# Will this change to a Trainium2 kernel pass its check?

The kernel runs 3 model parts in a row (mamba780, stable3, mt5d) on the 8 cores of one Trainium2 chip. It is written with Tile and Bass and kept as a source tree under src/, which a build step joins into one file. The check builds it, runs it in the instruction-level simulator with the race detector on, and compares the outputs with a reference. The source before the change passes.

## The change

~~~diff
--- a/src/common/consts.py
+++ b/src/common/consts.py
@@ -2,6 +2,7 @@
 from src.common.types import ALU, BF, F32, P
 EPS = (1e-5, 1e-6)
 class Consts:
+    LN_EXP = "natural_log_exp_and_others"
     def __init__(self, core):
         nc, keep = core.nc, core.arena.region("keep")
         self.keep = keep
--- a/src/common/exchange.py
+++ b/src/common/exchange.py
@@ -1,16 +1,16 @@
 from src.common.types import CORES
 GROUP = [list(range(CORES))]
 class Gather:
-    def __init__(self, core, *pairs, patterns=None):
+    def __init__(self, core, *pairs, stream=None):
         self.pairs = pairs
         outs = [dst for dst, _, _ in pairs]
-        with core.tc.collective(replica_groups=GROUP, shared_outs=outs, sems=len(pairs)) as cc:
+        with core.tc.collective(replica_groups=GROUP, shared_outs=outs, sems=len(pairs), stream=stream) as cc:
             incs = [
                 cc.remote_dma_broadcast_einops(dst, src, remote_sem=sem, repeat=pattern or "R p f -> S p R f")
                 for (dst, src, pattern), sem in zip(pairs, cc.sems)
             ]
             for (dst, _, _), sem, inc in zip(pairs, cc.sems, incs):
                 cc.wait_inc(sem, inc, acquire=[dst])
-def gather(core, dst, src, pattern=None):
-    Gather(core, (dst, src, pattern))
+def gather(core, dst, src, pattern=None, stream=None):
+    Gather(core, (dst, src, pattern), stream=stream)
 
--- a/src/common/stream.py
+++ b/src/common/stream.py
@@ -1,5 +1,5 @@
 from concourse import bass
-LONGEST = 2048
+LONGEST = 1536
 def rows_by_partition(src, blocks):
     return src.rearrange("(p j) c -> p j c", j=blocks)
 def rows_by_block(src, width):
--- a/src/main.py
+++ b/src/main.py
@@ -29,7 +29,7 @@
 def tile_stack_mamba780_stable3_mt5d_kernel(tc, ins, outs):
     nc = tc.nc
     with tc.sbuf_pool(name="arena", bufs=1) as sbuf, tc.psum_pool(name="banks", bufs=1) as psum:
-        core = Core(tc, ins, outs, Arena(sbuf, psum), pid=nc.partition_id())
+        core = Core(tc, ins, outs, Arena(sbuf, psum))
         core.consts = Consts(core)
         with tc.manual_schedule():
             schedule.run(core)
--- a/src/mamba780/layer.py
+++ b/src/mamba780/layer.py
@@ -3,6 +3,7 @@
 from src.mamba780 import conv, decay, inproj, mix, outproj
 def front(core, w):
     nc = core.nc
+    nc.scalar.preload_act_table_set(core.consts.LN_EXP)
     xg = inproj.transposed_input(core, w)
     r, spread = inproj.row_scale(core, w)
     dt, step = decay.time_steps(core, w, xg, r)
@@ -21,5 +22,7 @@
     nc.scalar.activation(gate[:], gate[:], ACT.Silu)
     link = mix.masked_link(core, w, u2)
     values = mix.weighted_values(core, w, u2, dt)
-    return mix.mix(core, w, u2, fade, link, values, gate, cols)
+    send = mix.mix(core, w, u2, fade, link, values, gate, cols)
+    nc.scalar.preload_act_table_set(core.consts.LN_EXP)
+    return send
 
--- a/src/mamba780/outproj.py
+++ b/src/mamba780/outproj.py
@@ -21,6 +21,6 @@
     nc.vector.scalar_tensor_tensor(y[:], ps[:], r[:], w.x_cols[:], op0=ALU.mult, op1=ALU.add)
     y0 = core.consts.keep.tile([P, CORES, c.COLS], BF, name="y0")
     gather(core, y0[:], y[:])
-    nc.scalar.dma_start(out=core.outs[0][:, :], in_=y0[:].rearrange("p r f -> p (r f)"))
+    nc.gpsimd.dma_start(out=core.outs[0][:, :], in_=y0[:].rearrange("p r f -> p (r f)"))
     return y0
 
--- a/src/mamba780/plan.py
+++ b/src/mamba780/plan.py
@@ -9,6 +9,12 @@
         self.acts = acts
         self.x = acts.tile([P, c.D], BF, name="m_x")
         stream.load(core, self.x[:], ins["mamba780_x"][:, :])
+        w_u = ins["mamba780_w_u"]
+        self.w_u = mw.tile([P, c.KD, c.VAL], BF, name="m_wu")
+        self.w_pg = mw.tile([P, c.KD, c.PG], BF, name="m_wpg")
+        self.w_z = mw.tile([P, c.KD, c.VAL], BF, name="m_wz")
+        stream.load(core, self.w_pg[:], stream.rows_by_partition(w_u[:, c.INNER : c.INNER + c.PG], c.KD))
+        core.pid = nc.partition_id()
         self.g_a = acts.tile([P, c.KD], BF, name="m_ga")
         stream.small(core, self.g_a[:], ins["mamba780_g_a"].rearrange("(p j) -> p j", j=c.KD))
         self.w_dt = mw.tile([P, c.KD, c.HEADS], BF, name="m_wdt")
@@ -28,12 +34,7 @@
         stream.small(core, self.rows[c.UB * c.TAPS :, :], ins["mamba780_g_o"].rearrange("(m p) -> m p", p=P))
         self.x_cols = acts.tile([P, c.COLS], BF, name="m_xcols")
         stream.small(core, self.x_cols[:], stream.columns(ins["mamba780_x"], core, 0, c.COLS, c.COLS), "gpsimd")
-        self.w_u = mw.tile([P, c.KD, c.VAL], BF, name="m_wu")
-        self.w_pg = mw.tile([P, c.KD, c.PG], BF, name="m_wpg")
-        self.w_z = mw.tile([P, c.KD, c.VAL], BF, name="m_wz")
-        w_u = ins["mamba780_w_u"]
         stream.load(core, self.w_u[:], stream.rows_by_partition(stream.columns(w_u, core, 0, c.VAL, c.VAL), c.KD))
-        stream.load(core, self.w_pg[:], stream.rows_by_partition(w_u[:, c.INNER : c.INNER + c.PG], c.KD))
         stream.load(core, self.w_z[:], stream.rows_by_partition(ins["mamba780_w_z"][:, :], c.KD))
         self.w_o = mw.tile([P, CORES * c.VB, c.COLS], BF, name="m_wo")
         stream.load(core, self.w_o[:], stream.rows_by_block(ins["mamba780_w_o"][:, :], P))
--- a/src/mt5d/layer.py
+++ b/src/mt5d/layer.py
@@ -1,10 +1,7 @@
 from src.common.exchange import Gather
 from src.common.types import BF, CORES, F32, P
-from src.mt5d import attention, mlp, norm, output, selfattn
+from src.mt5d import attention, mlp, norm, output
 from src.mt5d import config as c
-def self_half(core, w, x2, mask, q):
-    h, x = norm.first(core, w, x2)
-    return selfattn.run(core, w, h, x, mask, q)
 def cross_half(core, w, x, keys, values, q):
     h = norm.columns(core, w, x, 1, 1, "t_hc")
     attention.place_queries(core, q, attention.project_queries(core, h, w.w["cq"], 0, "t_cq"))
--- a/src/mt5d/memory.py
+++ b/src/mt5d/memory.py
@@ -23,6 +23,6 @@
     t = w.mem_side.tile
     every_k = t([P, CORES, c.KD * c.MINE_MEM], BF, name="t_ck")
     every_v = t([c.MINE_MEM, CORES, c.D], BF, name="t_cv")
-    Gather(core, (every_k[:], keys[:].rearrange("p m n -> p (m n)"), None), (every_v[:], values[:], None))
+    Gather(core, (every_k[:], keys[:].rearrange("p m n -> p (m n)"), None), (every_v[:], values[:], None), stream="side")
     return every_k, every_v
 
--- a/src/mt5d/selfattn.py
+++ b/src/mt5d/selfattn.py
@@ -25,9 +25,8 @@
     every = t([c.T, 3, CORES, c.COLS], BF, name="t_qkv")
     gather(core, every[:], own[:], "R p n f -> S p n R f")
     return every[:].rearrange("p n r f -> p n (r f)")
-def run(core, w, h, x, mask, q):
+def run(core, w, rows, x, mask, q):
     nc, t = core.nc, w.acts.tile
-    rows = project(core, w, h)
     banks = [core.arena.bank(5 + i, [P, c.KD, c.T], BF, name=f"t_qktps{i}") for i in range(2)]
     for i in range(2):
         for m in range(c.KD):
--- a/src/schedule.py
+++ b/src/schedule.py
@@ -4,48 +4,61 @@
 from src.mt5d import attention as mt5_attention
 from src.mt5d import layer as mt5
 from src.mt5d import memory as mt5_memory
+from src.mt5d import norm as mt5_norm
 from src.mt5d import plan as mt5_plan
 from src.mt5d import selfattn as mt5_self
 from src.stable3 import keys as stable_keys
 from src.stable3 import norm, oproj, qkv, scores, softmax, tables, values
 from src.stable3 import plan as stable_plan
+CHUNK = 5
 def run(core):
     m = mamba_plan.Weights(core)
     s = stable_plan.Weights(core)
     kt = stable_keys.Transposer(core)
     send = mamba.front(core, m)
     every = mamba_out.exchange(core, m, send)
-    kt.pump(6)
     tab = tables.Tables(core, s)
     y0 = mamba_out.project_out(core, m, every)
-    kt.pump(8)
+    kt.pump(CHUNK)
     cached = stable_plan.Values(core)
     x = oproj.doubled(core, s, y0)
     xn = norm.normalized(core, s, y0)
-    kt.pump(3)
     h = norm.transposed(core, s, xn)
     turned = qkv.queries(core, s, tab, h)
     spread = scores.spread_queries(core, s, tab, turned)
+    kt.pump(CHUNK)
     k = qkv.turn_rows(core, s, qkv.project(core, s, h, "k", 5))
     v = qkv.project(core, s, h, "v", 6)
+    out = stable_plan.Output(core)
     own = qkv.own_scores(core, s, turned, k)
-    out = stable_plan.Output(core)
-    kt.pump(stable_keys.UNITS)
-    sc = scores.cache_scores(core, s, kt, spread)
+    sc = scores.CacheScores(core, s, kt, spread)
+    sc.chunk()
+    sc.chunk()
+    for _ in range(4):
+        kt.pump(CHUNK)
+        sc.chunk()
     t = mt5_plan.Weights(core)
+    p, new = softmax.weights(core, s, sc.out, own)
     t.load_qkv()
-    p, new = softmax.weights(core, s, sc, own)
-    mixed = values.mix(core, s, tab, cached, p, new, v)
+    mix = values.Mix(core, s, tab, p, new, v)
+    for i in range(values.CHUNKS):
+        mix.chunk(i, cached)
+        if i:
+            mix.fold(i - 1)
+    mix.fold(values.CHUNKS - 1)
     t.load_memory()
-    x2 = oproj.run(core, s, out, mixed, x)
     for n in ("o", "cq", "co"):
         t.load_square(n)
     t.load_mlp()
+    x2 = oproj.near(core, s, out, mix.out, x)
     mask = mt5_self.causal(core, t)
     q_self, q_cross = (mt5_attention.blank_queries(core, t, n) for n in ("t_qself", "t_qcross"))
+    h, x0 = mt5_norm.first(core, t, x2)
+    rows = mt5_self.project(core, t, h)
+    oproj.far(core, s, out, x, x2)
     keys, vals = mt5_memory.project(core, t)
     keys, vals = mt5_memory.exchange(core, t, keys, vals)
-    xs = mt5.self_half(core, t, x2, mask, q_self)
+    xs = mt5_self.run(core, t, rows, x0, mask, q_self)
     xc = mt5.cross_half(core, t, xs, keys, vals, q_cross)
     mt5.mlp_half(core, t, xc)
 
--- a/src/stable3/oproj.py
+++ b/src/stable3/oproj.py
@@ -7,8 +7,8 @@
     flat = y0[:].rearrange("p r f -> p (r f)")
     width = flat.shape[1]
     x = w.small.tile([c.B, c.D], BF, name="s_x")
-    core.nc.scalar.dma_start(out=x[:, :width], in_=flat[c.FIRST :, :])
-    core.nc.scalar.dma_start(out=x[:, width:], in_=flat[c.FIRST :, : c.D - width])
+    core.nc.gpsimd.dma_start(out=x[:, :width], in_=flat[c.FIRST :, :])
+    core.nc.gpsimd.dma_start(out=x[:, width:], in_=flat[c.FIRST :, : c.D - width])
     return x
 def project(core, w, every, weight, x, first, width, bank, name):
     ps = core.arena.bank(bank, [c.B, width], name=f"s_{name}ps")
@@ -17,16 +17,17 @@
     y = w.late.tile([c.B, width], BF, name=f"s_y{name}")
     core.nc.vector.tensor_tensor(y[:], ps[:], x[:, bass.ds(core.pid * width + first, width)], op=ALU.add)
     return y
-def run(core, w, out, mixed, x):
-    every = w.late.tile([c.E, CORES, c.HEADS * c.B], BF, name="s_every")
+def near(core, w, out, mixed, x):
+    every = w.every = w.late.tile([c.E, CORES, c.HEADS * c.B], BF, name="s_every")
     gather(core, every[:], mixed[:].rearrange("e n b -> e (n b)"))
-    near = project(core, w, every, out.near, x, 0, c.NEAR, 5, "near")
+    own = project(core, w, every, out.near, x, 0, c.NEAR, 5, "near")
     x2 = core.consts.keep.tile([c.B, CORES, c.NEAR], BF, name="x2")
-    gather(core, x2[:], near[:])
-    far = project(core, w, every, out.far, x, c.X2, c.FAR, 6, "far")
+    gather(core, x2[:], own[:])
+    return x2
+def far(core, w, out, x, x2):
+    own = project(core, w, w.every, out.far, x, c.X2, c.FAR, 6, "far")
     rest = w.late.tile([c.B, CORES, c.FAR], BF, name="s_rest")
-    gather(core, rest[:], far[:])
-    core.nc.scalar.dma_start(out=core.outs[1][:, : c.X2], in_=x2[:].rearrange("p r f -> p (r f)"))
-    core.nc.scalar.dma_start(out=core.outs[1][:, c.X2 :], in_=rest[:].rearrange("p r f -> p (r f)"))
-    return x2
+    gather(core, rest[:], own[:], stream="side")
+    core.nc.sync.dma_start(out=core.outs[1][:, : c.X2], in_=x2[:].rearrange("p r f -> p (r f)"))
+    core.nc.sync.dma_start(out=core.outs[1][:, c.X2 :], in_=rest[:].rearrange("p r f -> p (r f)"))
 
--- a/src/stable3/scores.py
+++ b/src/stable3/scores.py
@@ -1,7 +1,8 @@
 from src.common.matmul import BankGroup
-from src.common.types import ACT, ALU, BF, P
+from src.common.types import ACT, ALU, BF, F32, P
 from src.stable3 import config as c
 PAIRS_A_BANK = 16
+PAIRS_A_CHUNK = 8
 def spread_queries(core, w, tables, turned):
     nc = core.nc
     out = w.small.tile([P, len(c.PARTS), c.PAIRS, c.HEADS], BF, name="s_qspread")
@@ -16,24 +17,33 @@
             else:
                 nc.vector.tensor_scalar(out[:, part, :, :], src, mask, None, op0=ALU.mult)
     return out
-def cache_scores(core, w, kt, queries):
-    nc = core.nc
-    out = w.small.tile([P, c.B * c.SLO], name="s_s", dtype=core.consts.ident32[:].dtype)
-    ps = core.arena.bank(5, [P, c.PAIRS, c.COMBOS, c.HEADS], name="s_sps")
-    for bank in range(c.PAIRS // PAIRS_A_BANK):
-        add = BankGroup(nc, PAIRS_A_BANK * c.BLOCKS)
-        for pair in range(bank * PAIRS_A_BANK, (bank + 1) * PAIRS_A_BANK):
+class CacheScores:
+    def __init__(self, core, w, kt, queries):
+        self.core, self.kt, self.queries = core, kt, queries
+        self.out = w.small.tile([P, c.B * c.SLO], F32, name="s_s")
+        self.chunks = 0
+    def chunk(self):
+        pairs = range(self.chunks * PAIRS_A_CHUNK, (self.chunks + 1) * PAIRS_A_CHUNK)
+        bank = pairs[0] // PAIRS_A_BANK
+        if pairs[0] % PAIRS_A_BANK == 0:
+            self.ps = self.core.arena.bank(5 + bank, [P, PAIRS_A_BANK, c.COMBOS, c.HEADS], name=f"s_sps{bank}")
+            self.add = BankGroup(self.core.nc, PAIRS_A_BANK * c.BLOCKS)
+        for pair in pairs:
             for k in range(c.BLOCKS):
                 combos = c.combos(k)
-                add(
-                    ps[:, pair, combos[0] : combos[-1] + 1, :],
-                    kt.block(pair, k),
-                    queries[:, c.FIRST_PART[k] : c.FIRST_PART[k + 1], pair, :],
+                self.add(
+                    self.ps[:, pair % PAIRS_A_BANK, combos[0] : combos[-1] + 1, :],
+                    self.kt.block(pair, k),
+                    self.queries[:, c.FIRST_PART[k] : c.FIRST_PART[k + 1], pair, :],
                 )
-    flat = ps[:].rearrange("p a c n -> p (a c) n")
-    for n in range(c.HEADS):
-        rows = slice(n * c.SHI, (n + 1) * c.SHI)
-        engine = nc.vector.tensor_copy if n % 2 else nc.scalar.copy
-        engine(out[rows, :], flat[rows, :, n])
-    return out
+        self.chunks += 1
+        if pairs[-1] % PAIRS_A_BANK == PAIRS_A_BANK - 1:
+            self._own_heads(bank)
+    def _own_heads(self, bank):
+        nc = self.core.nc
+        flat = self.ps[:].rearrange("p a c n -> p (a c) n")
+        cols = slice(bank * PAIRS_A_BANK * c.COMBOS, (bank + 1) * PAIRS_A_BANK * c.COMBOS)
+        for n in range(c.HEADS):
+            rows = slice(n * c.SHI, (n + 1) * c.SHI)
+            (nc.vector.tensor_copy if n % 2 else nc.scalar.copy)(self.out[rows, cols], flat[rows, :, n])
 
--- a/src/stable3/values.py
+++ b/src/stable3/values.py
@@ -1,45 +1,54 @@
 from src.common.matmul import BankGroup
 from src.common.types import ALU, BF, F32, P
 from src.stable3 import config as c
-PAIRS_A_BANK = 8
-def mix(core, w, tables, values, p, new, v):
-    nc, t, parts = core.nc, w.late.tile, len(c.PARTS)
-    diag = t([c.B, c.HEADS, c.B], BF, name="s_pdiag")
-    for n in range(c.HEADS):
-        nc.vector.tensor_scalar(diag[:, n, :], core.consts.ident[: c.B, : c.B], new[:, n : n + 1], None, op0=ALU.mult)
-    total = core.arena.bank(1, [c.E, c.B, c.HEADS], name="s_lps")
-    add = BankGroup(nc, c.SLO + c.HEADS)
-    by_slo = p[:].rearrange("p (b s) n -> p s b n", s=c.SLO)
-    for s in range(c.SLO):
-        add(total[:], core.consts.ones[:, : c.E], by_slo[:, s, :, :])
-    for n in range(c.HEADS):
-        add(total[:, :, n], core.consts.ones[: c.B, : c.E], diag[:, n, :])
-    folded = core.arena.over("s_qspread", [P, c.PAIRS, parts, c.HEADS], BF, name="s_pv")
-    by_pair = p[:].rearrange("p (a c) n -> p a c n", c=c.COMBOS)
-    for group in range(c.PAIRS // PAIRS_A_BANK):
-        ps = core.arena.bank(2 + group % 3, [P, PAIRS_A_BANK, parts, c.HEADS], name=f"s_pvps{group}")
-        add = BankGroup(nc, PAIRS_A_BANK * c.BLOCKS)
-        pairs = range(group * PAIRS_A_BANK, (group + 1) * PAIRS_A_BANK)
-        for i, pair in enumerate(pairs):
+PAIRS_A_CHUNK = 8
+CHUNKS = c.PAIRS // PAIRS_A_CHUNK
+class Mix:
+    def __init__(self, core, w, tables, p, new, v):
+        nc, t, parts = core.nc, w.late.tile, len(c.PARTS)
+        self.core, self.tables, self.w = core, tables, w
+        self.by_pair = p[:].rearrange("p (a c) n -> p a c n", c=c.COMBOS)
+        diag = t([c.B, c.HEADS, c.B], BF, name="s_pdiag")
+        for n in range(c.HEADS):
+            nc.vector.tensor_scalar(diag[:, n, :], core.consts.ident[: c.B, : c.B], new[:, n : n + 1], None, op0=ALU.mult)
+        total = core.arena.bank(1, [c.E, c.B, c.HEADS], name="s_lps")
+        add = BankGroup(nc, c.SLO + c.HEADS)
+        by_slo = p[:].rearrange("p (b s) n -> p s b n", s=c.SLO)
+        for s in range(c.SLO):
+            add(total[:], core.consts.ones[:, : c.E], by_slo[:, s, :, :])
+        for n in range(c.HEADS):
+            add(total[:, :, n], core.consts.ones[: c.B, : c.E], diag[:, n, :])
+        self.inverse = t([c.E, c.B, c.HEADS], F32, name="s_linv")
+        nc.vector.reciprocal(self.inverse[:], total[:])
+        self.folded = core.arena.over("s_qspread", [P, c.PAIRS, parts, c.HEADS], BF, name="s_pv")
+        self.sums = core.arena.bank(0, [c.E, c.PAIRS, 2, c.HEADS], name="s_ops")
+        self.add = BankGroup(nc, c.HEADS + CHUNKS * parts)
+        by_b = self.sums[:].rearrange("e a b n -> e (a b) n")
+        for n in range(c.HEADS):
+            self.add(by_b[:, :, n], v[:, n, :], diag[:, n, :])
+        self.out = t([c.E, c.HEADS, c.B], BF, name="s_mix")
+    def chunk(self, i, values):
+        core, nc, parts = self.core, self.core.nc, len(c.PARTS)
+        ps = core.arena.bank(2 + i % 3, [P, PAIRS_A_CHUNK, parts, c.HEADS], name=f"s_pvps{i}")
+        add = BankGroup(nc, PAIRS_A_CHUNK * c.BLOCKS)
+        first = i * PAIRS_A_CHUNK
+        pairs = slice(first, first + PAIRS_A_CHUNK)
+        for j in range(PAIRS_A_CHUNK):
             for k in range(c.BLOCKS):
                 combos = c.combos(k)
                 add(
-                    ps[:, i, c.FIRST_PART[k] : c.FIRST_PART[k + 1], :],
-                    values.block(pair, k),
-                    by_pair[:, pair, combos[0] : combos[-1] + 1, :],
+                    ps[:, j, c.FIRST_PART[k] : c.FIRST_PART[k + 1], :],
+                    values.block(first + j, k),
+                    self.by_pair[:, first + j, combos[0] : combos[-1] + 1, :],
                 )
-        mask = tables.holds[:].unsqueeze(1).unsqueeze(3).to_broadcast([P, PAIRS_A_BANK, parts, c.HEADS])
-        nc.vector.tensor_tensor(folded[:, pairs[0] : pairs[-1] + 1, :, :], ps[:], mask, op=ALU.mult)
-    sums = core.arena.bank(0, [c.E, c.PAIRS, 2, c.HEADS], name="s_ops")
-    add = BankGroup(nc, parts + c.HEADS)
-    for part, (k, combo) in enumerate(c.PARTS):
-        add(sums[:, :, combo // c.SLO, :], tables.fold[:, k, :], folded[:, :, part, :])
-    by_b = sums[:].rearrange("e a b n -> e (a b) n")
-    for n in range(c.HEADS):
-        add(by_b[:, :, n], v[:, n, :], diag[:, n, :])
-    inverse = t([c.E, c.B, c.HEADS], F32, name="s_linv")
-    nc.vector.reciprocal(inverse[:], total[:])
-    out = t([c.E, c.HEADS, c.B], BF, name="s_mix")
-    nc.vector.tensor_tensor(out[:].rearrange("e n b -> e b n"), by_b, inverse[:], op=ALU.mult)
-    return out
+        mask = self.tables.holds[:].unsqueeze(1).unsqueeze(3).to_broadcast([P, PAIRS_A_CHUNK, parts, c.HEADS])
+        nc.vector.tensor_tensor(self.folded[:, pairs, :, :], ps[:], mask, op=ALU.mult)
+    def fold(self, i):
+        nc, first = self.core.nc, i * PAIRS_A_CHUNK
+        pairs, bs = slice(first, first + PAIRS_A_CHUNK), slice(2 * first, 2 * (first + PAIRS_A_CHUNK))
+        for part, (k, combo) in enumerate(c.PARTS):
+            self.add(self.sums[:, pairs, combo // c.SLO, :], self.tables.fold[:, k, :], self.folded[:, pairs, part, :])
+        by_b = self.sums[:].rearrange("e a b n -> e (a b) n")
+        dst = self.out[:].rearrange("e n b -> e b n")[:, bs, :]
+        nc.vector.tensor_tensor(dst, by_b[:, bs, :], self.inverse[:, bs, :], op=ALU.mult)
 
~~~

## Review

The change moves the partition id, the weight loads, the queues of several output copies, the collective streams and the chunking of the stable3 cache scores. Which files make up src, and where does the arena lie?

~~~text
$ wc -l src/*
    1 src/NAME
  206 src/build.py
   47 src/common/arena.py
   25 src/common/consts.py
   14 src/common/core.py
   15 src/common/exchange.py
    9 src/common/matmul.py
   15 src/common/norms.py
   15 src/common/softmax.py
   12 src/common/stream.py
    9 src/common/transpose.py
   10 src/common/types.py
   35 src/main.py
   14 src/mamba780/config.py
   22 src/mamba780/conv.py
   34 src/mamba780/decay.py
   42 src/mamba780/inproj.py
   24 src/mamba780/layer.py
   50 src/mamba780/mix.py
   25 src/mamba780/outproj.py
   39 src/mamba780/plan.py
   66 src/mt5d/attention.py
   17 src/mt5d/config.py
   28 src/mt5d/layer.py
   27 src/mt5d/memory.py
   27 src/mt5d/mlp.py
   40 src/mt5d/norm.py
   21 src/mt5d/output.py
   35 src/mt5d/plan.py
   39 src/mt5d/selfattn.py
   50 src/schedule.py
   24 src/stable3/config.py
   28 src/stable3/keys.py
   17 src/stable3/layer.py
   38 src/stable3/norm.py
   31 src/stable3/oproj.py
   67 src/stable3/plan.py
   42 src/stable3/qkv.py
   38 src/stable3/scores.py
   31 src/stable3/softmax.py
   44 src/stable3/tables.py
   44 src/stable3/values.py
 1417 total
~~~

The listing shows 1417 lines in 42 entries, with src/common/arena.py at 47 lines. How does src/common/arena.py place regions, banks and overlays?

~~~text
$ cat -n src/common/arena.py | sed -n '1,47p'
1	from src.common.types import BF, BYTES, F32
2	BANK = 2048
3	SBUF_PLAN = {
4	    "kt": (0, 71_680),
5	    "vc": (71_680, 51_200),
6	    "vlast": (61_440, 10_240),
7	    "l1": (71_680, 51_200),
8	    "wqkv": (122_880, 38_400),
9	    "so": (122_880, 20_480),
10	    "l2b": (143_360, 17_920),
11	    "mw": (161_280, 33_952),
12	    "l2": (161_280, 33_952),
13	    "keep": (195_232, 17_248),
14	    "tw": (0, 61_440),
15	    "tm": (71_680, 51_200),
16	    "l3": (161_280, 33_952),
17	}
18	def size_of(shape, dtype):
19	    need = BYTES[dtype]
20	    for n in shape[1:]:
21	        need *= n
22	    return -(-need // 32) * 32
23	class Region:
24	    def __init__(self, arena, name):
25	        self.arena, self.name = arena, name
26	        self.at, self.size = SBUF_PLAN[name]
27	        self.end = self.at + self.size
28	    def tile(self, shape, dtype=BF, name=None):
29	        need = size_of(shape, dtype)
30	        assert self.at + need <= self.end, f"region {self.name} is full at {name}: {need} > {self.end - self.at}"
31	        offset, self.at = self.at, self.at + need
32	        return self.arena.place(offset, shape, dtype, name)
33	class Arena:
34	    def __init__(self, sbuf, psum):
35	        self.sbuf, self.psum = sbuf, psum
36	        self.places = {}
37	    def region(self, name):
38	        return Region(self, name)
39	    def place(self, offset, shape, dtype, name):
40	        self.places[name] = (offset, size_of(shape, dtype))
41	        return self.sbuf.tile(list(shape), dtype, offset=offset, name=name)
42	    def over(self, old, shape, dtype=BF, name=None):
43	        at, size = self.places[old]
44	        assert size_of(shape, dtype) <= size, f"{name} does not fit over {old}"
45	        return self.place(at, shape, dtype, name)
46	    def bank(self, first, shape, dtype=F32, name=None):
47	        return self.psum.tile(list(shape), dtype, offset=first * BANK, name=name)
~~~

Lines 3 to 17 of src/common/arena.py give fixed byte ranges, and lines 40 to 47 place tiles and banks at explicit offsets. Which regions do the mt5 tiles of src/mt5d/plan.py take, and can one lie over a tile that oproj.far now reads later?

~~~text
$ cat -n src/mt5d/plan.py | sed -n '1,35p'
1	from src.common import stream
2	from src.common.types import BF, CORES, P
3	from src.mt5d import config as c
4	class Weights:
5	    def __init__(self, core):
6	        self.core, ins = core, core.ins
7	        self.region, self.mem_side = core.arena.region("tw"), core.arena.region("tm")
8	        self.acts = core.arena.region("l3")
9	        self.w = {}
10	        self.gains = core.consts.keep.tile([P, 3, c.KD], BF, name="t_gains")
11	        for i, n in enumerate(("g_a", "g_c", "g_m")):
12	            stream.small(core, self.gains[:, i, :], ins["mt5d_" + n].rearrange("(p j) -> p j", j=c.KD), "gpsimd")
13	    def load_qkv(self):
14	        w = self.w["qkv"] = self.region.tile([P, 3, c.KD, c.COLS], BF, name="t_wqkv")
15	        for i, n in enumerate("qkv"):
16	            stream.load(self.core, w[:, i, :, :], stream.rows_by_partition(self.core.ins["mt5d_w_" + n][:, :], c.KD))
17	    def load_memory(self):
18	        self.mem = self.mem_side.tile([c.MINE_MEM, c.D], BF, name="t_mem")
19	        stream.load(self.core, self.mem[:], self.core.ins["mt5d_mem"][:, :])
20	        for n in ("ck", "cv"):
21	            self._square(n, True)
22	    def load_square(self, n):
23	        self._square(n, n == "cq")
24	    def load_mlp(self):
25	        core = self.core
26	        for n in ("gate", "up"):
27	            w = self.w[n] = self.region.tile([P, c.KD, c.HID], BF, name="t_w" + n)
28	            stream.load(core, w[:], stream.rows_by_partition(core.ins["mt5d_w_" + n][:, :], c.KD))
29	        w = self.w["down"] = self.region.tile([P, CORES * c.HB, c.COLS], BF, name="t_wdown")
30	        stream.load(core, w[:], stream.rows_by_block(core.ins["mt5d_w_down"][:, :], P))
31	    def _square(self, n, by_partition):
32	        w = self.w[n] = self.region.tile([P, c.KD, c.D], BF, name="t_w" + n)
33	        src = self.core.ins["mt5d_w_" + n][:, :]
34	        view = stream.rows_by_partition(src, c.KD) if by_partition else stream.rows_by_block(src, P)
35	        stream.load(self.core, w[:], view)
~~~

The change moves oproj.far behind mt5_norm.first and mt5_self.project; the tile s_x of the small region is read there, and l3 covers the same bytes as l2. Which tiles do the stable3 files place, and in which regions and banks?

~~~text
$ grep -rnE '(\.tile\(|\bt\(\[|\.bank\(|\.over\(|\.region\(|small\.tile|late\.tile|mt\()' src/stable3
src/stable3/norm.py:7:    nc, t = core.nc, w.small.tile
src/stable3/norm.py:10:    stats = t([P, pieces, 6], F32, name="s_stats")
src/stable3/norm.py:15:    moments = t([P, 2], F32, name="s_moments")
src/stable3/norm.py:17:    r = t([P, 1], F32, name="s_r")
src/stable3/norm.py:19:    out = t([P, flat.shape[1]], BF, name="s_xn")
src/stable3/norm.py:24:    gains = w.small.tile([P, 2, c.KD], F32, name="s_gains32")
src/stable3/norm.py:26:    h = w.small.tile([P, c.KD, c.B], BF, name="s_h")
src/stable3/norm.py:28:        ps = core.arena.bank(bank, [P, blocks, P], BF, name=f"s_xt{bank}")
src/stable3/values.py:6:    nc, t, parts = core.nc, w.late.tile, len(c.PARTS)
src/stable3/values.py:7:    diag = t([c.B, c.HEADS, c.B], BF, name="s_pdiag")
src/stable3/values.py:10:    total = core.arena.bank(1, [c.E, c.B, c.HEADS], name="s_lps")
src/stable3/values.py:17:    folded = core.arena.over("s_qspread", [P, c.PAIRS, parts, c.HEADS], BF, name="s_pv")
src/stable3/values.py:20:        ps = core.arena.bank(2 + group % 3, [P, PAIRS_A_BANK, parts, c.HEADS], name=f"s_pvps{group}")
src/stable3/values.py:33:    sums = core.arena.bank(0, [c.E, c.PAIRS, 2, c.HEADS], name="s_ops")
src/stable3/values.py:40:    inverse = t([c.E, c.B, c.HEADS], F32, name="s_linv")
src/stable3/values.py:42:    out = t([c.E, c.HEADS, c.B], BF, name="s_mix")
src/stable3/tables.py:8:        grid = small.tile([P, c.BLOCKS, c.COMBOS], F32, name="s_grid")
src/stable3/tables.py:16:        self.holds = small.tile([P, len(c.PARTS)], F32, name="s_holds")
src/stable3/tables.py:20:        self.spread = small.tile([c.E, c.COMBOS, c.E], BF, name="s_spread")
src/stable3/tables.py:22:        self.fold = small.tile([P, c.BLOCKS, c.E], BF, name="s_fold")
src/stable3/tables.py:23:        ps = core.arena.bank(7, [P, c.BLOCKS, c.E], BF, name="s_foldps")
src/stable3/tables.py:32:        shifts = small.tile([c.E, 2, c.E], F32, name="s_shifts")
src/stable3/tables.py:38:        out32 = small.tile([c.E, c.E], F32, name="s_turn32")
src/stable3/tables.py:42:        out = small.tile([c.E, c.E], BF, name="s_turnm")
src/stable3/plan.py:8:        region = core.arena.region("wqkv")
src/stable3/plan.py:9:        small = self.small = core.arena.region("l2")
src/stable3/plan.py:10:        self.late = core.arena.region("l2b")
src/stable3/plan.py:13:            w = self.w[n] = region.tile([P, c.KD, c.COLS], BF, name="s_w" + n)
src/stable3/plan.py:17:        self.gains = small.tile([P, 2, c.KD], BF, name="s_gains")
src/stable3/plan.py:22:        self.turn = small.tile([c.E, 3], BF, name="s_turn")
src/stable3/plan.py:29:        self.angles = small.tile([c.B, 2, c.HALF], BF, name="s_angles")
src/stable3/plan.py:37:        self.core, self.at = core, core.arena.region("kt").at
src/stable3/plan.py:47:        region = core.arena.region("vc")
src/stable3/plan.py:51:                region = core.arena.region("vlast")
src/stable3/plan.py:52:            t = region.tile([P, CHUNK, c.SLO * c.E], BF, name=f"s_v{i}")
src/stable3/plan.py:61:        region = core.arena.region("so")
src/stable3/plan.py:63:        self.near = region.tile([c.E, c.D // c.E, c.NEAR], BF, name="s_wnear")
src/stable3/plan.py:64:        self.far = region.tile([c.E, c.D // c.E, c.FAR], BF, name="s_wfar")
src/stable3/scores.py:7:    out = w.small.tile([P, len(c.PARTS), c.PAIRS, c.HEADS], BF, name="s_qspread")
src/stable3/scores.py:9:        ps = core.arena.bank(2 + k % 3, [P, c.PAIRS, 2, c.HEADS], name=f"s_qsps{k}")
(71 lines in all)
~~~

Which tiles and PSUM banks do the mt5d files place, and with which shapes?

~~~text
$ grep -rnE '(\.tile|\bt\(|\.bank\(|\.over\(|\.region\(|gather\(|Gather\(|def |dma_start)' src/mt5d
src/mt5d/selfattn.py:8:def causal(core, w):
src/mt5d/selfattn.py:9:    nc, t = core.nc, w.acts.tile
src/mt5d/selfattn.py:10:    later = t([c.T, c.T], BF, name="t_later")
src/mt5d/selfattn.py:15:    pick = t([c.T, c.ROWS // c.MINE, c.MINE], BF, name="t_pick")
src/mt5d/selfattn.py:19:def project(core, w, h):
src/mt5d/selfattn.py:20:    nc, t = core.nc, w.acts.tile
src/mt5d/selfattn.py:21:    ps = core.arena.bank(4, [c.T, 3, c.COLS], name="t_qkvps")
src/mt5d/selfattn.py:23:    own = t([c.T, 3, c.COLS], BF, name="t_qkvown")
src/mt5d/selfattn.py:25:    every = t([c.T, 3, CORES, c.COLS], BF, name="t_qkv")
src/mt5d/selfattn.py:26:    gather(core, every[:], own[:], "R p n f -> S p n R f")
src/mt5d/selfattn.py:28:def run(core, w, h, x, mask, q):
src/mt5d/selfattn.py:29:    nc, t = core.nc, w.acts.tile
src/mt5d/selfattn.py:31:    banks = [core.arena.bank(5 + i, [P, c.KD, c.T], BF, name=f"t_qktps{i}") for i in range(2)]
src/mt5d/selfattn.py:36:    keys = t([P, c.KD, c.T], BF, name="t_k")
src/mt5d/norm.py:6:def first(core, w, x2):
src/mt5d/norm.py:7:    nc, t = core.nc, w.acts.tile
src/mt5d/norm.py:9:    total, r = t([c.T, 1], F32, name="t_ss"), t([c.T, 1], F32, name="t_r")
src/mt5d/norm.py:10:    junk = t([c.T, c.D], BF, name="t_junk")
src/mt5d/norm.py:13:    xn = t([c.T, c.D], BF, name="t_xn")
src/mt5d/norm.py:16:    raw = core.arena.bank(2, [P, c.KD, c.T], BF, name="t_xtps")
src/mt5d/norm.py:18:    x = t([P, c.KD, c.MINE], F32, name="t_x0")
src/mt5d/norm.py:20:    scaled = core.arena.bank(3, [P, c.KD, c.T], BF, name="t_xnps")
src/mt5d/norm.py:22:    h = t([P, c.KD, c.T], BF, name="t_h")
src/mt5d/norm.py:25:def gain(w, i, n):
src/mt5d/norm.py:27:def columns(core, w, x, i, bank, name):
src/mt5d/norm.py:28:    nc, t = core.nc, w.acts.tile
src/mt5d/norm.py:29:    squares = t([P, c.KD, c.MINE], F32, name=name + "sq")
src/mt5d/norm.py:31:    ps = core.arena.bank(bank, [P, c.MINE], name=name + "ps")
src/mt5d/norm.py:34:    r = t([P, c.MINE], F32, name=name + "r")
src/mt5d/norm.py:36:    scaled = t([P, c.KD, c.MINE], F32, name=name + "xr")
src/mt5d/norm.py:38:    h = t([P, c.KD, c.MINE], BF, name=name)
src/mt5d/output.py:5:def residual(core, w, every):
src/mt5d/output.py:6:    nc, t = core.nc, w.acts.tile
src/mt5d/output.py:7:    by_block = core.arena.over("t_wcv", [P, c.KD, CORES, c.MINE], F32, name="t_everyxj")
src/mt5d/output.py:9:    ps = core.arena.bank(0, [c.T, c.KD, P], name="t_xps")
src/mt5d/output.py:12:    out = core.arena.over("t_wcq", [c.T, P, c.KD], F32, name="t_xrows")
src/mt5d/output.py:15:def finish(core, w, rows, y):
src/mt5d/output.py:16:    nc, t = core.nc, w.acts.tile
src/mt5d/output.py:17:    every = core.arena.over("t_wck", [c.T, CORES, c.COLS], F32, name="t_everyy")
src/mt5d/output.py:18:    gather(core, every[:], y[:])
(100 lines in all)
~~~

What sizes does src/stable3/config.py give for c.B, c.D, c.PARTS, c.PAIRS and the widths?

~~~text
$ cat -n src/stable3/config.py | sed -n '1,24p'
1	from src.common.types import CORES, P
2	B = 96
3	FIRST = P - B
4	D = 2560
5	HEADS = 32 // CORES
6	E = 80
7	COLS = HEADS * E
8	GROUPS = ((0, 8), (8, 4), (12, 8))
9	KD = 20
10	HALF = 10
11	SLO = 4
12	SHI = 32
13	PAIRS = B // 2
14	BLOCKS = 5
15	COMBOS = 8
16	SCALE = 0.111803399
17	EPS = 1e-6
18	NEAR = 96
19	FAR = 224
20	X2 = CORES * NEAR
21	def combos(k):
22	    return range(P * k // E, (P * k + P - 1) // E + 1)
23	PARTS = [(k, combo) for k in range(BLOCKS) for combo in combos(k)]
24	FIRST_PART = [sum(len(combos(j)) for j in range(k)) for k in range(BLOCKS + 1)]
~~~

src/stable3/config.py gives B 96, D 2560, E 80, BLOCKS 5, COMBOS 8, PAIRS 48. Which l3 tiles does src/mt5d/norm.py place in norm.first, in what order, and which engines write them?

~~~text
$ cat -n src/mt5d/norm.py | sed -n '1,40p'
1	from concourse import bass
2	from src.common import norms
3	from src.common.transpose import transpose_blocks
4	from src.common.types import ALU, BF, F32, P
5	from src.mt5d import config as c
6	def first(core, w, x2):
7	    nc, t = core.nc, w.acts.tile
8	    flat = x2[:].rearrange("p r f -> p (r f)")
9	    total, r = t([c.T, 1], F32, name="t_ss"), t([c.T, 1], F32, name="t_r")
10	    junk = t([c.T, c.D], BF, name="t_junk")
11	    norms.square_sum(core, total[:], flat, junk[:])
12	    norms.inv_root(core, r[:], total[:], c.D, c.EPS)
13	    xn = t([c.T, c.D], BF, name="t_xn")
14	    nc.vector.tensor_scalar(xn[:], flat, r[:], None, op0=ALU.mult)
15	    mine = bass.ds(core.pid * c.MINE, c.MINE)
16	    raw = core.arena.bank(2, [P, c.KD, c.T], BF, name="t_xtps")
17	    transpose_blocks(core, raw, flat, range(c.KD), stride=c.KD)
18	    x = t([P, c.KD, c.MINE], F32, name="t_x0")
19	    nc.vector.tensor_copy(x[:], raw[:, :, mine])
20	    scaled = core.arena.bank(3, [P, c.KD, c.T], BF, name="t_xnps")
21	    transpose_blocks(core, scaled, xn, range(c.KD), stride=c.KD)
22	    h = t([P, c.KD, c.T], BF, name="t_h")
23	    nc.vector.tensor_tensor(h[:], scaled[:], gain(w, 0, c.T), op=ALU.mult)
24	    return h, x
25	def gain(w, i, n):
26	    return w.gains[:, i, :].unsqueeze(2).to_broadcast([P, c.KD, n])
27	def columns(core, w, x, i, bank, name):
28	    nc, t = core.nc, w.acts.tile
29	    squares = t([P, c.KD, c.MINE], F32, name=name + "sq")
30	    nc.vector.tensor_tensor(squares[:], x[:], x[:], op=ALU.mult)
31	    ps = core.arena.bank(bank, [P, c.MINE], name=name + "ps")
32	    for j in range(c.KD):
33	        nc.tensor.matmul(ps[:], lhsT=core.consts.ones32[:], rhs=squares[:, j, :], start=j == 0, stop=j == c.KD - 1)
34	    r = t([P, c.MINE], F32, name=name + "r")
35	    norms.inv_root(core, r[:], ps[:], c.D, c.EPS)
36	    scaled = t([P, c.KD, c.MINE], F32, name=name + "xr")
37	    nc.vector.tensor_tensor(scaled[:], x[:], r[:].unsqueeze(1).to_broadcast([P, c.KD, c.MINE]), op=ALU.mult)
38	    h = t([P, c.KD, c.MINE], BF, name=name)
39	    nc.vector.tensor_tensor(h[:], scaled[:], gain(w, i, c.MINE), op=ALU.mult)
40	    return h
~~~

src/mt5d/norm.py lines 9 to 22 place t_ss, t_r, t_junk, t_xn, t_x0 and t_h, with t_xn written on nc.vector. What values of T, D, MINE, ROWS and KD does src/mt5d/config.py set, which fix the l3 offsets?

~~~text
$ cat -n src/mt5d/config.py | sed -n '1,17p'
1	from src.common.types import CORES, P
2	T = 96
3	MINE = T // CORES
4	D = 768
5	KD = D // P
6	HEADS = 12
7	E = 64
8	GROUPS = 2
9	ROWS = HEADS // GROUPS * MINE
10	MEM = 640
11	MINE_MEM = MEM // CORES
12	HID = 2048 // CORES
13	HB = HID // P
14	COLS = D // CORES
15	SCALE = 0.125
16	EPS = 1e-6
17	MASKED = -1e30
~~~

How large are the tiles of blank_queries in src/mt5d/attention.py, and in which region do they lie?

~~~text
$ cat -n src/mt5d/attention.py | sed -n '1,66p'
1	from src.common.matmul import chain
2	from src.common.softmax import softmax_rows
3	from src.common.transpose import transpose
4	from src.common.types import ALU, BF, F32, P
5	from src.mt5d import config as c
6	WIDE = c.ROWS + 24
7	PT_PER_BANK = 4
8	def blank_queries(core, w, name):
9	    out = w.acts.tile([P, c.GROUPS, 3 * WIDE], BF, name=name)
10	    core.nc.gpsimd.memset(out[:], 0.0)
11	    return out
12	def place_queries(core, out, src):
13	    nc = core.nc
14	    cells = out[:].rearrange("p g (m w) -> p g m w", w=WIDE)
15	    for half in range(2):
16	        rows = slice(half * c.E, (half + 1) * c.E)
17	        part = src[rows, :, :].rearrange("p (g m) q -> p g m q", g=c.GROUPS)
18	        (nc.scalar.copy if half else nc.vector.tensor_copy)(cells[rows, :, :, half * c.MINE : (half + 1) * c.MINE], part)
19	def project_queries(core, h, weight, bank, name):
20	    ps = core.arena.bank(bank, [P, c.KD, c.MINE], name=name + "ps")
21	    for m in range(c.KD):
22	        chain(core.nc, ps[:, m, :], [(weight[:, j, m * P : (m + 1) * P], h[:, j, :]) for j in range(c.KD)])
23	    return ps
24	def attend(core, w, q, keys, values, banks, name, mask=None):
25	    nc, t = core.nc, w.acts.tile
26	    score_bank, tp_bank, out_bank = banks
27	    size, blocks = values[0].shape[0], len(values)
28	    pieces = -(-blocks * size // 512)
29	    width = blocks * size // pieces
30	    ps = core.arena.bank(score_bank, [c.ROWS, c.GROUPS, pieces, 512 if pieces > 1 else width], name=name + "s")
31	    for g in range(c.GROUPS):
32	        for i in range(pieces):
33	            pairs = [(q[:, g, mm * c.ROWS : (mm + 1) * c.ROWS], keys(3 * g + mm, i)) for mm in range(3)]
34	            chain(nc, ps[:, g, i, :width], pairs + ([mask] if mask else []))
35	    p = softmax_rows(core, t, ps[:, :, :, :width], c.SCALE, name)
36	    banks_used = -(-blocks // PT_PER_BANK)
37	    rows = c.GROUPS * c.ROWS
38	    tp = core.arena.bank(tp_bank, [size, banks_used, 1024], BF, name=name + "tp")
39	    pt = t([size, blocks, rows], BF, name=name + "pt")
40	    for k in range(banks_used):
41	        count = min(PT_PER_BANK, blocks - k * PT_PER_BANK)
42	        for i in range(count):
43	            b = k * PT_PER_BANK + i
44	            for g in range(c.GROUPS):
45	                dst = tp[:, k, i * rows + g * c.ROWS : i * rows + (g + 1) * c.ROWS]
46	                transpose(core, dst, p[:, g, b * size : (b + 1) * size])
47	        src = tp[:, k, : count * rows].rearrange("p (b r) -> p b r", r=rows)
48	        (nc.scalar.copy if k else nc.vector.tensor_copy)(pt[:, k * PT_PER_BANK : k * PT_PER_BANK + count, :], src)
49	    ps = core.arena.bank(out_bank, [P, c.KD, 2 * c.MINE], name=name + "o")
50	    for m in range(c.KD):
51	        cols = slice(m * 2 * c.MINE, (m + 1) * 2 * c.MINE)
52	        chain(nc, ps[:, m, :], [(values[b][:, m * P : (m + 1) * P], pt[:, b, cols]) for b in range(blocks)])
53	    out = t([P, c.KD, c.MINE], BF, name=name + "out")
54	    for half in range(2):
55	        rows = slice(half * c.E, (half + 1) * c.E)
56	        (nc.scalar.copy if half else nc.vector.tensor_copy)(out[rows, :, :], ps[rows, :, half * c.MINE : (half + 1) * c.MINE])
57	    return out
58	def add_projection(core, w, x, mixed, weight, bank, name):
59	    nc = core.nc
60	    ps = core.arena.bank(bank, [P, c.KD, c.MINE], name=name + "ps")
61	    for m in range(c.KD):
62	        cols = slice(m, m + c.KD * (P - 1) + 1, c.KD)
63	        chain(nc, ps[:, m, :], [(weight[:, j, cols], mixed[:, j, :]) for j in range(c.KD)])
64	    out = w.acts.tile([P, c.KD, c.MINE], F32, name=name)
65	    nc.vector.tensor_tensor(out[:], ps[:], x[:], op=ALU.add)
66	    return out
~~~

The printed sizes put s_x at l2 + 3616 to 8736 (32-byte rounding) and t_xn at l3 + 4256 to 5792, with t_junk at 2720 to 4256, on one base 161280, so both overlap s_x, which in the new order is still unread by oproj.far when t_xn is written. What do the pages in docs say on manual_schedule, explicit tile offsets and slots that wait on each other?

~~~text
$ grep -rnE 'manual_schedule|offset=|released?\b.*(tile|slot)|deadlock' docs
(library or docs, not printed)
~~~

The docs grep pointed to lines 48 to 65 and 184 of docs/trainium-docs/programming-models/02-tile.md, which say that inside a tc.manual_schedule() region without engines= every engine issues in written order, and that the first write of a tile placed by offset= is held back while older tiles on the same bytes are still to be used. What do lines 46 to 67 say of an old tile that is used after a newer tile's write over it?

~~~text
$ cat -n docs/trainium-docs/programming-models/02-tile.md | sed -n '46,67p'
(library or docs, not printed)
~~~

The docs say a tile's first write waits for the last use of older tiles on its bytes and, inside tc.manual_schedule() without engines= as in src/main.py, each engine keeps written order; oproj.py line 18 adds s_x on nc.vector behind t_xn. Could the build stop earlier: does src/common/core.py accept Core without pid, and does it need any field that the change leaves unset?

~~~text
$ cat -n src/common/core.py | sed -n '1,14p'
1	from dataclasses import dataclass, field
2	from typing import Any
3	@dataclass
4	class Core:
5	    tc: Any
6	    ins: dict
7	    outs: list
8	    arena: Any
9	    pid: Any = None
10	    consts: Any = None
11	    live: dict = field(default_factory=dict)
12	    @property
13	    def nc(self):
14	        return self.tc.nc
~~~

src/common/core.py line 9 makes pid a settable field, so it is not a build error on that line. The sums below place t_junk and t_xn over s_x. Does the build find the resulting cycle?

## Verdict

1. The change moves oproj.far, with its read of s_x, behind mt5_norm.first and mt5_self.project. Before, oproj.run read s_x for near and far before any l3 tile was written.
2. l2 and l3 both start at 161280 (arena.py lines 12, 16). In l2, 96+32+64+160+64+1280+800+640+320+160 = 3616 bytes lie ahead of s_x; D in BF gives 5120 bytes per partition, so s_x is 3616 to 8736.
3. In l3, 192+160+1152+1152+32+32 = 2720. t_junk is 2720 to 4256 and t_xn 4256 to 5792. Both overlap s_x.
4. A first write waits for the last use of the older tile on its bytes (02-tile.md line 48). That last use is now far's tensor_tensor on nc.vector (oproj.py line 18).
5. main.py line 34 keeps every engine in written order. t_xn is written on nc.vector (norm.py line 14) ahead of far's add, so nc.vector waits for its own later instruction.
6. PSUM reads in Mix.fold before the group ends, and the moved Pool DMAs, stay open. The cycle in step 5 weighs most: the build likely stops.

Forecast: deadlock.

## The check

~~~text
tile_stack_mamba780_stable3_mt5d.py: 39 modules, 1268 lines
E   concourse.bass_interp.DeadlockException: Deadlock detected!
E   Tile t_junk_1802 (needed by I-1803, InstActivation from src/common/norms.py:7) is waiting for a slot of tag 'offset=164000 bytes=1536 bufs=1 align_bytes=32' of pool 'arena' (bufs=1); live tiles on the bytes of that tag's free slots: s_x_606.
E   Tile t_qkv_1835 (needed by I-1836, InstRemoteDMABroadcastHostgenTriggerAnt from src/common/exchange.py:7) is waiting for a slot of tag 'offset=169088 bytes=4608 bufs=1 align_bytes=32' of pool 'arena' (bufs=1); live tiles on the bytes of that tag's free slots: s_x_606.
E   If tiles on the same bytes must be live at the same time, give one of them other bytes, for example with offset= or a larger ring window.
Core 0 deadlocked waiting for tile slot t_junk_1802 (space=SB, bytes=196608, tag=Some("offset=164000 bytes=1536 bufs=1 align_bytes=32_arena_95")) in I-1803
Core 0 deadlocked waiting for tile slot t_qkv_1835 (space=SB, bytes=589824, tag=Some("offset=169088 bytes=4608 bufs=1 align_bytes=32_arena_95")) in I-1836
(cores stuck: [0]; every core's waits and its program are in check.log)
1 failed
~~~

## Finding the cause

The build stopped at t_junk at offset 164000, with s_x live on its bytes, as 161280 + 2720 gives, and t_qkv at 169088 waits likewise. The keep region has 17248 bytes at 195232. Which tiles lie in keep over the whole of src, and is there room for the 5120 bytes of s_x?

~~~text
$ grep -rnE keep src
src/stable3/oproj.py:24:    x2 = core.consts.keep.tile([c.B, CORES, c.NEAR], BF, name="x2")
src/mamba780/outproj.py:22:    y0 = core.consts.keep.tile([P, CORES, c.COLS], BF, name="y0")
src/common/arena.py:13:    "keep": (195_232, 17_248),
src/common/consts.py:7:        nc, keep = core.nc, core.arena.region("keep")
src/common/consts.py:8:        self.keep = keep
src/common/consts.py:9:        self.ident = keep.tile([P, P], BF, name="ident")
src/common/consts.py:10:        self.ident32 = keep.tile([P, P], F32, name="ident32")
src/common/consts.py:13:        self._eps = keep.tile([P, len(EPS)], F32, name="eps")
src/common/consts.py:16:        self.ones32 = keep.tile([P, P], F32, name="ones32")
src/common/consts.py:17:        self.ones = keep.tile([P, P], BF, name="ones")
src/common/consts.py:20:        self.upto = keep.tile([P, P], F32, name="upto")
src/mt5d/plan.py:10:        self.gains = core.consts.keep.tile([P, 3, c.KD], BF, name="t_gains")
~~~

The keep tiles are ident, ident32, eps, ones32, ones, upto, y0, x2 and t_gains over the whole of src, where y0 depends on mamba780's COLS. What COLS does src/mamba780/config.py set, so that the room left for s_x can be counted?

~~~text
$ cat -n src/mamba780/config.py | sed -n '1,14p'
1	from src.common.types import CORES, P
2	T = 128
3	D = 1536
4	KD = D // P
5	HEADS = 48 // CORES
6	E = 64
7	VAL = HEADS * E
8	VB = VAL // P
9	PG = 256
10	UB = VB + PG // P
11	TAPS = 4
12	INNER = VAL * CORES
13	COLS = D // CORES
14	EPS = 1e-5
~~~

src/mamba780/config.py gives COLS 1536/8 = 192, so y0 takes 8 x 192 x 2 = 3072 bytes. With 256+512+32+512+256+512 for the constants, 3072 for y0, 1536 for x2, 64 for t_gains and 5120 for s_x, keep holds 11872 of 17248. Does the kernel build and pass with s_x in keep?

The scheduler names t_junk at offset 164000, written by the Square of src/common/norms.py line 7, waiting on s_x; t_qkv at 169088 waits on s_x too. s_x lies in l2 at 161280 + 3616, and l3 starts at the same 161280. The change split oproj.run and put oproj.far behind mt5_norm.first and mt5_self.project in src/schedule.py, so the last use of s_x, far's tensor_tensor on nc.vector, now follows t_xn's write on nc.vector, which needs t_r, t_ss and so the Square. The Square waits for far's add, and far's add waits in written order behind t_xn. No other l2 tile is named. keep is shared with no other region in arena.py lines 3 to 17, so s_x can live there until far.

~~~diff
--- a/src/stable3/oproj.py
+++ b/src/stable3/oproj.py
@@ -6,7 +6,7 @@
 def doubled(core, w, y0):
     flat = y0[:].rearrange("p r f -> p (r f)")
     width = flat.shape[1]
-    x = w.small.tile([c.B, c.D], BF, name="s_x")
+    x = core.consts.keep.tile([c.B, c.D], BF, name="s_x")
     core.nc.gpsimd.dma_start(out=x[:, :width], in_=flat[c.FIRST :, :])
     core.nc.gpsimd.dma_start(out=x[:, width:], in_=flat[c.FIRST :, : c.D - width])
     return x
~~~

The build likely no longer stops at t_junk, since s_x leaves the bytes that l3 covers, and keep has room for it. The check then likely passes; the partial reads of s_ops in Mix.fold and the slot reuse across streams were not followed to their end and could still fail.

~~~text
tile_stack_mamba780_stable3_mt5d.py: 39 modules, 1268 lines
Relative error of output 0 in the simulator: 4.059e-03
Relative error of output 1 in the simulator: 5.106e-03
Relative error of output 2 in the simulator: 7.867e-03
1 passed
~~~

## Why

The change splits oproj.run and, in src/schedule.py, writes oproj.far behind mt5_norm.first and mt5_self.project. s_x in l2 shares bytes with t_junk and t_xn in l3. square_sum's activation into t_junk (src/common/norms.py:7) waits for the last use of s_x, far's add on nc.vector. Within tc.manual_schedule(), that add stays behind t_xn on nc.vector, and t_xn needs t_r, computed from that activation's sum. The build stopped, naming t_junk and t_qkv as waiting on s_x. With s_x in keep and the new order kept, the check passed. That edit freed t_junk, t_xn and t_qkv together, so the runs do not isolate their waits.

To carry away: with s_x on l3's bytes, its last read held when written ahead of the mt5 norm and failed behind it; with s_x in keep, that late read held.

Read before the verdict: src/common/arena.py:1-47, src/mt5d/plan.py:1-35, src/stable3/config.py:1-24, src/mt5d/norm.py:1-40, src/mt5d/config.py:1-17, src/mt5d/attention.py:1-66, docs/trainium-docs/programming-models/02-tile.md:46-67, src/common/core.py:1-14.
